# Will this change to a Trainium2 kernel pass its check?

The kernel runs 3 model parts in a row (retnet, t5enc, opt) on the 8 cores of one Trainium2 chip. It is written with Tile and Bass and kept as a source tree under src/, which a build step joins into one file. The check builds it, runs it in the instruction-level simulator with the race detector on, and compares the outputs with a reference. The source before the change passes.

## The change

~~~diff
--- a/src/common/gather.py
+++ b/src/common/gather.py
@@ -5,5 +5,6 @@
     out, slot = flat.rearrange("p (r f) -> p r f", r=CORES), env.exchange.slot()
     count = env.exchange.gather(out, mine.rearrange("p k t -> p (k t)"), slot)
     env.exchange.arrived(slot, count, out)
+    env.stream.yield_to(env.hidden[chunk.home])
     return Gathered(flat.rearrange("p (r k t) -> p r k t", r=CORES, k=KT), chunk)
 
--- a/src/common/loom.py
+++ b/src/common/loom.py
@@ -26,6 +26,9 @@
         for stage in stages:
             for us in stage:
                 self.step(us)
+    def some(self, stage, steps):
+        for _ in range(steps):
+            self.step(next(stage))
     def braid(self, *shares):
         live = [[0.0, total, stage] for stage, total in shares]
         while live:
--- a/src/common/stream.py
+++ b/src/common/stream.py
@@ -27,6 +27,7 @@
 class Stream:
     def __init__(self, env, loads):
         self.env, self.waiting, self.live, self.head, self.count = env, list(loads), [], 0, 0
+        self.behind = None
         self.lanes = [env.tc.alloc_semaphore(f"weights{i}") for i in range(LANES)]
     def room(self, need):
         if not self.live:
@@ -46,10 +47,17 @@
             self.issue(load)
             self.live.append(load)
     def issue(self, load):
-        lane = self.lanes[self.count % LANES]
+        nc, lane, tiles = self.env.nc, self.lanes[self.count % LANES], [load.tile]
         self.count += 1
-        with self.env.tc.tile_critical(name="weights", done={(lane, DONE): [load.tile]}):
-            self.env.nc.sync.dma_start(out=load.tile, in_=load.view()).then_inc(lane, DONE)
+        if self.behind is not None:
+            tiles.append(self.behind)
+        with self.env.tc.tile_critical(name="weights", done={(lane, DONE): tiles}):
+            if self.behind is not None:
+                nc.sync.keepalive_nop([nc.sync.lower_ap(self.behind)])
+            nc.sync.dma_start(out=load.tile, in_=load.view()).then_inc(lane, DONE)
+        self.behind = None
+    def yield_to(self, tile):
+        self.behind = tile
     def free(self, load):
         load.freed = True
         while self.live and self.live[0].freed:
--- a/src/common/vectors.py
+++ b/src/common/vectors.py
@@ -1,8 +1,8 @@
 from src.common.kinds import BF16, F32, P
 GROUPS = (
     ("retnet_g_a", 1, 16), ("retnet_g_m", 1, 16), ("t5enc_g_a", 1, 16), ("t5enc_g_m", 1, 16),
-    ("opt_g_a", 2, 16), ("opt_b_a", 2, 16),
-    ("opt_g_m", 2, 16), ("opt_b_m", 2, 16), ("opt_b_o", 2, 16), ("opt_b_down", 2, 16),
+    (None, 4, 16),
+    ("opt_g_a", 2, 16), ("opt_b_a", 2, 16), ("opt_g_m", 2, 16), ("opt_b_m", 2, 16), ("opt_b_o", 2, 16), ("opt_b_down", 2, 16),
     ("opt_b_up", 2, 8), ("opt_b_q", 2, 2), ("opt_b_k", 2, 2), ("opt_b_v", 2, 2),
 )
 class Vectors:
@@ -19,7 +19,7 @@
         nc.vector.memset(rows_in, 0.0)
         for name, layers, rows in GROUPS:
             first = self.where[name][0] - b * P
-            if 0 <= first < P:
+            if name and 0 <= first < P:
                 src = env.ins[name]
                 src = src.rearrange("l (m p) -> (l m) p", p=P) if layers > 1 else src.rearrange("(m p) -> m p", p=P)
                 nc.scalar.dma_start(out=rows_in[first : first + layers * rows, :], in_=src)
@@ -28,6 +28,10 @@
         turned = self.env.arena.bank(self.bank, [P, P], BF16)
         self.env.nc.tensor.transpose(turned, rows_in, self.env.const.identity)
         self.env.nc.vector.tensor_copy(self.cols[:, b * P : (b + 1) * P], turned)
+    def later(self, b):
+        rows_in = self.load(b)
+        yield 12.0
+        self.turn(b, rows_in)
     def get(self, name, layer=0):
         first, rows = self.where[name]
         return self.cols[:, first + layer * rows : first + (layer + 1) * rows]
--- a/src/retnet/ingest.py
+++ b/src/retnet/ingest.py
@@ -40,6 +40,7 @@
     for j in range(chunk.tiles):
         src = env.ins["retnet_x"][chunk.tile_cols(j), :].rearrange("(r t) f -> r t f", r=CORES)
         nc.gpsimd.dma_start(out=rows[j * GRAIN : (j + 1) * GRAIN, :], in_=src[bass.ds(pid, 1), :, :].rearrange("r t f -> (r t) f"))
+    yield 8.0
     turned = arena.bank(bank, [P, KT, chunk.own], BF16)
     for k in range(KT):
         nc.tensor.transpose(turned[:, k, :], rows[:, k * P : (k + 1) * P], env.const.identity[: chunk.own, : chunk.own])
--- a/src/retnet/layer.py
+++ b/src/retnet/layer.py
@@ -5,29 +5,28 @@
 from src.common.project_out import partial_sums
 from src.common.residual import streams
 from src.common.settle import to_hidden, to_layer
-from src.retnet import ingest, mlp, project, tables
+from src.retnet import ingest, mlp, project
 from src.retnet.config import CHUNKS, EPS
 from src.retnet.plan import VT, Buffers, Weights
 from src.retnet.retention import Retention
+from src.retnet.tables import Tables
 NORM_BANK, STAT_BANK, OUT_BANK = 7, 6, 6
 class Retnet:
     def __init__(self, env, weights):
         self.env, self.w, self.bufs = env, weights, Buffers(env)
         self.evac, self.x = Evac(env.nc), streams(env, CHUNKS)
-        self.turn = Banks(env.arena, (4, 5, 6))
+        self.turn, self.tables = Banks(env.arena, (4, 5, 6)), Tables(env, self.bufs)
         self.hidden, self.attention = [None, None], [None, None]
         self.first, self.second = [None, None], [None, None]
     def gain(self, name):
         return self.env.vectors.get(name)
-    def tables(self):
-        tables.rotation(self.env, self.bufs, self.turn)
-        tables.decay(self.env, self.bufs)
+    def own_stream(self):
+        for c in CHUNKS:
+            yield from ingest.own_rows(self.env, c, self.x[c.index], 7)
     def load_rows(self, c):
         return ingest.load_rows(self.env, c)
     def ingest(self, c, rows):
         self.hidden[c.index] = yield from ingest.normed(self.env, c, rows, self.gain("retnet_g_a"), self.turn, self.evac)
-    def own_rows(self, c):
-        return ingest.own_rows(self.env, c, self.x[c.index], 7)
     def project(self, c, part):
         h, banks, last = self.hidden[c.index], self.env.banks, c is CHUNKS[-1]
         if part in ("q", "k"):
--- a/src/retnet/tables.py
+++ b/src/retnet/tables.py
@@ -1,25 +1,30 @@
 from src.common.kinds import ACT, ALU, BF16, F32, I32, P
 from src.retnet.config import KEY_SCALE, TOKENS
-def rotation(env, bufs, banks):
-    nc = env.nc
-    for i, (name, out) in enumerate((("retnet_cos", bufs.cos), ("retnet_sin", bufs.sin))):
-        rows = env.arena.sbuf("att", [P, TOKENS // P, P], BF16, bufs.temp + i * 1536)
-        nc.scalar.dma_start(out=rows, in_=env.ins[name].rearrange("(n p) c -> p n c", p=P))
-        turned = banks.take([P, TOKENS], BF16)
-        for n in range(TOKENS // P):
-            nc.tensor.transpose(turned[:, n * P : (n + 1) * P], rows[:, n, :], env.const.identity)
-        nc.vector.tensor_copy(out, turned)
-def decay(env, bufs):
-    nc = env.nc
-    gap = env.arena.sbuf("att", [P, TOKENS], I32, bufs.temp)
-    nc.gpsimd.iota(gap, pattern=[[1, TOKENS]], base=0, channel_multiplier=-1)
-    wide = env.arena.sbuf("att", [P, TOKENS], F32, bufs.temp + 4 * TOKENS)
-    nc.vector.tensor_scalar(wide, gap, 0, None, op0=ALU.max)
-    rate = env.arena.sbuf("att", [P, 1], BF16, bufs.temp + 8 * TOKENS)
-    nc.scalar.dma_start(out=rate, in_=env.ins["retnet_log_decay"][:].partition_broadcast(P))
-    rate32 = env.arena.sbuf("att", [P, 1], F32, bufs.temp + 8 * TOKENS + 32)
-    nc.vector.tensor_copy(rate32, rate)
-    nc.scalar.activation(wide, wide, ACT.Exp, scale=rate32)
-    nc.vector.tensor_scalar(wide, wide, KEY_SCALE, None, op0=ALU.mult)
-    nc.gpsimd.affine_select(bufs.fade, wide, pattern=[[1, TOKENS]], compare_op=ALU.is_ge, fill=0.0, base=0, channel_multiplier=-1)
+class Tables:
+    def __init__(self, env, bufs):
+        self.env, self.bufs = env, bufs
+        tile = lambda shape, dtype, at: env.arena.sbuf("att", shape, dtype, bufs.temp + at)
+        self.rows = [tile([P, TOKENS // P, P], BF16, i * 1536) for i in range(2)]
+        self.gap, self.wide = tile([P, TOKENS], I32, 3072), tile([P, TOKENS], F32, 3072 + 4 * TOKENS)
+        self.rate, self.rate32 = tile([P, 1], BF16, 9216), tile([P, 1], F32, 9248)
+    def load(self):
+        nc, ins = self.env.nc, self.env.ins
+        for rows, name in zip(self.rows, ("retnet_cos", "retnet_sin")):
+            nc.scalar.dma_start(out=rows, in_=ins[name].rearrange("(n p) c -> p n c", p=P))
+        nc.scalar.dma_start(out=self.rate, in_=ins["retnet_log_decay"][:].partition_broadcast(P))
+        nc.gpsimd.iota(self.gap, pattern=[[1, TOKENS]], base=0, channel_multiplier=-1)
+    def rotation(self, banks):
+        nc = self.env.nc
+        for rows, out in zip(self.rows, (self.bufs.cos, self.bufs.sin)):
+            turned = banks.take([P, TOKENS], BF16)
+            for n in range(TOKENS // P):
+                nc.tensor.transpose(turned[:, n * P : (n + 1) * P], rows[:, n, :], self.env.const.identity)
+            nc.vector.tensor_copy(out, turned)
+    def decay(self):
+        nc, wide = self.env.nc, self.wide
+        nc.vector.tensor_scalar(wide, self.gap, 0, None, op0=ALU.max)
+        nc.vector.tensor_copy(self.rate32, self.rate)
+        nc.scalar.activation(wide, wide, ACT.Exp, scale=self.rate32)
+        nc.vector.tensor_scalar(wide, wide, KEY_SCALE, None, op0=ALU.mult)
+        nc.gpsimd.affine_select(self.bufs.fade, wide, pattern=[[1, TOKENS]], compare_op=ALU.is_ge, fill=0.0, base=0, channel_multiplier=-1)
 
--- a/src/schedule.py
+++ b/src/schedule.py
@@ -39,36 +39,35 @@
     ret = Retnet(env, weights[0])
     env.stream = Stream(env, [x for w in weights for x in w.loads])
     rows = [ret.load_rows(a)]
+    gains = vectors.load(0)
+    ret.tables.load()
     env.stream.pump(1)
     rows.append(ret.load_rows(b))
     env.stream.pump()
-    first = vectors.load(0)
-    vectors.turn(0, first)
+    vectors.turn(0, gains)
     loom.run(ret.ingest(a, rows[0]))
-    ret.tables()
+    ret.tables.rotation(ret.turn)
+    ret.tables.decay()
     loom.braid((ret.project(a, "q"), 6.3), (ret.ingest(b, rows[1]), 3.2))
-    loom.run(ret.project(a, "k"), ret.project(a, "v"), ret.project(a, "gate"))
     env.pid = env.nc.gpsimd.partition_id()
-    for c in LONG:
-        ret.own_rows(c)
-    for i in (1, 2):
-        vectors.turn(i, vectors.load(i))
-    loom.run(ret.scores(a), ret.project(b, "q"), ret.mix(a))
+    loom.spawn(ret.own_stream())
+    loom.run(ret.project(a, "k"))
+    loom.run(ret.project(a, "v"), ret.project(a, "gate"), ret.scores(a), ret.project(b, "q"), ret.mix(a))
     norm = loom.spawn(ret.head_norm(a))
-    loom.run(ret.project(b, "k"))
+    loom.run(ret.project(b, "k"), ret.project(b, "v"))
     loom.join(norm)
     loom.run(ret.project_out(a))
     to_a = loom.spawn(ret.settle(a))
-    loom.run(ret.project(b, "v"), ret.project(b, "gate"), ret.scores(b))
+    for i in (1, 2):
+        loom.spawn(vectors.later(i))
+    loom.run(ret.project(b, "gate"), ret.scores(b), ret.mix(b))
+    norm = loom.spawn(ret.head_norm(b))
     up = ret.up(a, loom.join(to_a))
-    loom.step(next(up))
-    loom.run(ret.mix(b))
-    norm = loom.spawn(ret.head_norm(b))
-    loom.run(up)
+    loom.some(up, 3)
     loom.join(norm)
     loom.run(ret.project_out(b))
     to_b = loom.spawn(ret.settle(b))
-    loom.run(ret.down(a))
+    loom.run(up, ret.down(a))
     done_a = loom.spawn(ret.finish(a))
     loom.run(ret.up(b, loom.join(to_b)), ret.down(b))
     done_b = loom.spawn(ret.finish(b))
@@ -85,28 +84,50 @@
     for part in "kv":
         loom.run(t5.project(b, hid, part, env.banks))
     loom.braid((t5.attend(a), 20), (t5.project(b, hid, "q", side), 6.3))
-    loom.run(t5.project_out(a, side))
+    attend = t5.attend(b)
+    out = t5.project_out(a, side)
+    for _ in range(8):
+        loom.some(out, 2)
+        loom.some(attend, 1)
     to_a = loom.spawn(t5.settle(a))
-    loom.run(t5.attend(b), t5.project_out(b, side))
+    loom.run(out, attend, t5.project_out(b, side))
     to_b = loom.spawn(t5.settle(b))
     loom.run(t5.gated(a, loom.join(to_a), env.banks), t5.down(a, env.banks))
     done_a = loom.spawn(t5.finish(a))
-    loom.run(t5.gated(b, loom.join(to_b), env.banks), t5.down(b, env.banks))
-    done_b = loom.spawn(t5.finish(b))
-    hidden = loom.join(done_a)
+    loom.run(t5.gated(b, loom.join(to_b), env.banks))
+    opt_layers(env, weights[1:], t5, done_a)
+def opt_layers(env, weights, t5, done):
+    loom = env.loom
+    a, b = SHORT
+    hidden = loom.join(done)
     bufs = opt_plan.Buffers(env)
-    for i in range(2):
-        hidden = opt_layer(env, Opt(env, i, weights[1 + i], t5.opt_x, bufs), hidden)
+    filler = t5.down(LONG[1], env.banks)
+    first, second = (Opt(env, i, weights[i], t5.opt_x, bufs) for i in range(2))
+    for part in "kvq":
+        loom.run(first.project(a, hidden[0], part))
+    loom.braid((first.attend(a), 8), (all_parts(first, b, hidden[1]), 6.3))
+    loom.run(first.project_out(a))
+    to_a = loom.spawn(first.settle(a))
+    loom.braid((first.attend(b), 4), (take(filler, 5), 5))
+    loom.run(first.project_out(b))
+    to_b = loom.spawn(first.settle(b))
+    loom.run(filler)
+    loom.spawn(t5.finish(LONG[1]))
+    hidden = mlp(loom, first, (to_a, to_b))
+    tasks = []
+    for c in SHORT:
+        loom.run(all_parts(second, c, loom.join(hidden[c.index])), second.attend(c), second.project_out(c))
+        tasks.append(loom.spawn(second.settle(c)))
+    mlp(loom, second, tasks)
     while loom.tasks:
         loom.join(loom.tasks[0])
-def opt_layer(env, opt, hidden):
-    loom, tasks = env.loom, []
-    for c in SHORT:
-        h = hidden[c.index] if not hasattr(hidden[c.index], "gen") else loom.join(hidden[c.index])
-        for part in "kvq":
-            loom.run(opt.project(c, h, part))
-        loom.run(opt.attend(c), opt.project_out(c))
-        tasks.append(loom.spawn(opt.settle(c)))
+def all_parts(opt, c, hidden):
+    for part in "kvq":
+        yield from opt.project(c, hidden, part)
+def take(stage, steps):
+    for _ in range(steps):
+        yield next(stage)
+def mlp(loom, opt, tasks):
     out = []
     for c in SHORT:
         loom.run(opt.up(c, loom.join(tasks[c.index])), opt.down(c))
~~~

## Review

The change reorders the schedule, turns the table loader into a class with its tiles built early, and adds a stream order on hidden tiles. What order of tasks does src/schedule.py hold before the change?

~~~text
$ cat -n src/schedule.py | sed -n '1,80p'
1	from contextlib import ExitStack
2	from src.common.arena import Arena, Banks
3	from src.common.boundary import SendRing
4	from src.common.consts import Consts
5	from src.common.env import Env
6	from src.common.exchange import Exchange
7	from src.common.kinds import BF16, CORES, ENGINES, KT, MODEL, P
8	from src.common.loom import Loom
9	from src.common.settle import Turn
10	from src.common.stream import Stream
11	from src.common.tokens import LONG, SHORT
12	from src.common.vectors import Vectors
13	from src.opt import plan as opt_plan
14	from src.opt.layer import Opt
15	from src.retnet import plan as retnet_plan
16	from src.retnet.layer import Retnet
17	from src.t5enc import plan as t5enc_plan
18	from src.t5enc.layer import T5enc
19	def run(tc, ins, outs):
20	    with ExitStack() as stack:
21	        arena = Arena(stack.enter_context(tc.sbuf_pool(name="arena", bufs=1)), stack.enter_context(tc.psum_pool(name="banks", bufs=1)))
22	        env = Env(tc, ins, outs, arena)
23	        flat = lambda name: arena.sbuf(name, [P, CORES * KT * 48], BF16)
24	        env.hidden, env.recv = [flat(f"hidden{c}") for c in range(2)], [flat(f"recv{c}") for c in range(2)]
25	        chunks = (LONG, LONG, SHORT)
26	        env.landing = [[env.nc.dram_tensor(f"rows{i}_{c.index}", [c.width, MODEL], BF16)[:, :] for c in chunks[i]] for i in range(3)]
27	        receives = [*env.hidden, *env.recv, *(t for pair in env.landing for t in pair)]
28	        env.exchange = stack.enter_context(Exchange(tc, receives, slots=80))
29	        stack.enter_context(tc.manual_schedule(engines=ENGINES))
30	        env.loom, env.turn, env.sends = Loom(), Turn(), SendRing(arena)
31	        env.banks = Banks(arena, (0, 1, 2, 3))
32	        program(env)
33	def program(env):
34	    loom = env.loom
35	    weights = [retnet_plan.Weights(env.ins), t5enc_plan.Weights(env.ins), *(opt_plan.Weights(env.ins, i) for i in range(2))]
36	    a, b = LONG
37	    env.const = Consts(env)
38	    env.vectors = vectors = Vectors(env, bank=7)
39	    ret = Retnet(env, weights[0])
40	    env.stream = Stream(env, [x for w in weights for x in w.loads])
41	    rows = [ret.load_rows(a)]
42	    env.stream.pump(1)
43	    rows.append(ret.load_rows(b))
44	    env.stream.pump()
45	    first = vectors.load(0)
46	    vectors.turn(0, first)
47	    loom.run(ret.ingest(a, rows[0]))
48	    ret.tables()
49	    loom.braid((ret.project(a, "q"), 6.3), (ret.ingest(b, rows[1]), 3.2))
50	    loom.run(ret.project(a, "k"), ret.project(a, "v"), ret.project(a, "gate"))
51	    env.pid = env.nc.gpsimd.partition_id()
52	    for c in LONG:
53	        ret.own_rows(c)
54	    for i in (1, 2):
55	        vectors.turn(i, vectors.load(i))
56	    loom.run(ret.scores(a), ret.project(b, "q"), ret.mix(a))
57	    norm = loom.spawn(ret.head_norm(a))
58	    loom.run(ret.project(b, "k"))
59	    loom.join(norm)
60	    loom.run(ret.project_out(a))
61	    to_a = loom.spawn(ret.settle(a))
62	    loom.run(ret.project(b, "v"), ret.project(b, "gate"), ret.scores(b))
63	    up = ret.up(a, loom.join(to_a))
64	    loom.step(next(up))
65	    loom.run(ret.mix(b))
66	    norm = loom.spawn(ret.head_norm(b))
67	    loom.run(up)
68	    loom.join(norm)
69	    loom.run(ret.project_out(b))
70	    to_b = loom.spawn(ret.settle(b))
71	    loom.run(ret.down(a))
72	    done_a = loom.spawn(ret.finish(a))
73	    loom.run(ret.up(b, loom.join(to_b)), ret.down(b))
74	    done_b = loom.spawn(ret.finish(b))
75	    t5enc_then_opt(env, weights[1:], ret.x, done_a, done_b)
76	def t5enc_then_opt(env, weights, x, done_a, done_b):
77	    loom = env.loom
78	    a, b = LONG
79	    t5 = T5enc(env, weights[0], x)
80	    side = Banks(env.arena, (6, 7))
~~~

The diff puts env.hidden in the done list of a weight load. How does the stream place, issue and free its loads?

~~~text
$ cat -n src/common/stream.py | sed -n '1,80p'
1	from src.common.arena import REGIONS
2	from src.common.kinds import BF16, P
3	RING_BYTES = dict(REGIONS)["ring"]
4	LANES = 10
5	DONE = 16
6	class Load:
7	    def __init__(self, src, cols):
8	        self.src, self.cols = src, cols
9	        self.k, self.width = src.shape[0] // P, cols.stop - cols.start
10	        self.nbytes = self.k * self.width * 2
11	        self.tile, self.at, self.freed = None, None, False
12	    def view(self):
13	        return self.src[:, self.cols].rearrange("(k p) c -> p k c", p=P)
14	class Panels:
15	    def __init__(self, src, width):
16	        self.width = width
17	        self.loads = [Load(src, slice(c, min(c + width, src.shape[1]))) for c in range(0, src.shape[1], width)]
18	    def column(self, k, m):
19	        i, c = divmod(m * P, self.width)
20	        return self.loads[i].tile[:, k, c : c + P]
21	    def last_of(self, m):
22	        i, c = divmod((m + 1) * P, self.width)
23	        if c == 0:
24	            return self.loads[i - 1]
25	        end = self.loads[-1].cols
26	        return self.loads[-1] if (m + 1) * P == end.stop else None
27	class Stream:
28	    def __init__(self, env, loads):
29	        self.env, self.waiting, self.live, self.head, self.count = env, list(loads), [], 0, 0
30	        self.lanes = [env.tc.alloc_semaphore(f"weights{i}") for i in range(LANES)]
31	    def room(self, need):
32	        if not self.live:
33	            return 0
34	        tail = self.live[0].at
35	        if self.head > tail:
36	            if self.head + need <= RING_BYTES:
37	                return self.head
38	            return 0 if need <= tail else None
39	        return self.head if self.head + need <= tail else None
40	    def pump(self, most=None):
41	        while self.waiting and most != 0 and (at := self.room(self.waiting[0].nbytes)) is not None:
42	            most = None if most is None else most - 1
43	            load = self.waiting.pop(0)
44	            load.at, self.head = at, at + load.nbytes
45	            load.tile = self.env.arena.sbuf("ring", [P, load.k, load.width], BF16, at)
46	            self.issue(load)
47	            self.live.append(load)
48	    def issue(self, load):
49	        lane = self.lanes[self.count % LANES]
50	        self.count += 1
51	        with self.env.tc.tile_critical(name="weights", done={(lane, DONE): [load.tile]}):
52	            self.env.nc.sync.dma_start(out=load.tile, in_=load.view()).then_inc(lane, DONE)
53	    def free(self, load):
54	        load.freed = True
55	        while self.live and self.live[0].freed:
56	            self.live.pop(0)
57	        self.pump()
58	    def used(self, panels, m, last):
59	        if last and (load := panels.last_of(m)):
60	            self.free(load)
~~~

The diff adds an unnamed group of 4 layers by 16 rows to the vector list. How does src/common/vectors.py place and load the rows?

~~~text
$ cat -n src/common/vectors.py | sed -n '1,50p'
1	from src.common.kinds import BF16, F32, P
2	GROUPS = (
3	    ("retnet_g_a", 1, 16), ("retnet_g_m", 1, 16), ("t5enc_g_a", 1, 16), ("t5enc_g_m", 1, 16),
4	    ("opt_g_a", 2, 16), ("opt_b_a", 2, 16),
5	    ("opt_g_m", 2, 16), ("opt_b_m", 2, 16), ("opt_b_o", 2, 16), ("opt_b_down", 2, 16),
6	    ("opt_b_up", 2, 8), ("opt_b_q", 2, 2), ("opt_b_k", 2, 2), ("opt_b_v", 2, 2),
7	)
8	class Vectors:
9	    def __init__(self, env, bank):
10	        self.env, self.bank, self.where, row = env, bank, {}, 0
11	        for name, layers, rows in GROUPS:
12	            self.where[name] = (row, rows)
13	            row += layers * rows
14	        self.blocks = -(-row // P)
15	        self.cols = env.const.carve.tile([P, self.blocks * P], F32)
16	    def load(self, b):
17	        nc, env = self.env.nc, self.env
18	        rows_in = env.const.carve.tile([P, P], BF16)
19	        nc.vector.memset(rows_in, 0.0)
20	        for name, layers, rows in GROUPS:
21	            first = self.where[name][0] - b * P
22	            if 0 <= first < P:
23	                src = env.ins[name]
24	                src = src.rearrange("l (m p) -> (l m) p", p=P) if layers > 1 else src.rearrange("(m p) -> m p", p=P)
25	                nc.scalar.dma_start(out=rows_in[first : first + layers * rows, :], in_=src)
26	        return rows_in
27	    def turn(self, b, rows_in):
28	        turned = self.env.arena.bank(self.bank, [P, P], BF16)
29	        self.env.nc.tensor.transpose(turned, rows_in, self.env.const.identity)
30	        self.env.nc.vector.tensor_copy(self.cols[:, b * P : (b + 1) * P], turned)
31	    def get(self, name, layer=0):
32	        first, rows = self.where[name]
33	        return self.cols[:, first + layer * rows : first + (layer + 1) * rows]
~~~

GROUPS now sums to 348 rows, still 3 blocks of 128, with opt_g_a moved from row 64 to row 128. Hazards so far: bank 7 shared by spawned tasks (vectors.later, own_stream), temp bytes of the early Tables, order of gather and weight load, the DONE list on hidden. Who takes banks or arena bytes in src?

~~~text
$ grep -rnE 'bank\(|Banks\(|_BANK|\.take\(|arena\.sbuf|carve|\.temp\b' src
src/retnet/layer.py:12:NORM_BANK, STAT_BANK, OUT_BANK = 7, 6, 6
src/retnet/layer.py:17:        self.turn = Banks(env.arena, (4, 5, 6))
src/retnet/layer.py:38:        self.attention[c.index] = Retention(self.env, c, self.bufs, Banks(self.env.arena, (4, 5)), STAT_BANK)
src/retnet/layer.py:49:        make = lambda x: Rms(self.env, x, c.own, self.gain("retnet_g_m"), None, EPS, NORM_BANK)
src/retnet/layer.py:61:            return [(c, lambda: Rms(env, x, c.own, self.gain("t5enc_g_a"), None, EPS, NORM_BANK))]
src/retnet/layer.py:62:        return to_layer(env, self.second[c.index], x, None, 0, norms, OUT_BANK)
src/retnet/ingest.py:13:        rows.append(env.arena.sbuf(region, [P, MODEL], BF16, at + j * 4096))
src/retnet/ingest.py:18:    stat = arena.sbuf("norm", [P, 4, count], F32, chunk.index * 64)
src/retnet/ingest.py:20:        junk, total = arena.sbuf("norm", [P, MODEL], BF16, 1024 + j % 2 * 4096), stat[:, 0, j : j + 1]
src/retnet/ingest.py:31:        turned = banks.take([P, chunk.width], BF16)
src/retnet/ingest.py:39:    rows = arena.sbuf("norm", [chunk.own, MODEL], BF16, 9216)
src/retnet/ingest.py:43:    turned = arena.bank(bank, [P, KT, chunk.own], BF16)
src/retnet/tables.py:6:        rows = env.arena.sbuf("att", [P, TOKENS // P, P], BF16, bufs.temp + i * 1536)
src/retnet/tables.py:8:        turned = banks.take([P, TOKENS], BF16)
src/retnet/tables.py:14:    gap = env.arena.sbuf("att", [P, TOKENS], I32, bufs.temp)
src/retnet/tables.py:16:    wide = env.arena.sbuf("att", [P, TOKENS], F32, bufs.temp + 4 * TOKENS)
src/retnet/tables.py:18:    rate = env.arena.sbuf("att", [P, 1], BF16, bufs.temp + 8 * TOKENS)
src/retnet/tables.py:20:    rate32 = env.arena.sbuf("att", [P, 1], F32, bufs.temp + 8 * TOKENS + 32)
src/retnet/mlp.py:8:        bank = banks.take([P, chunk.width], F32)
src/retnet/project.py:10:        bank = banks.take([P, chunk.width], F32)
src/retnet/project.py:18:    temp = [arena.sbuf("att", [P, chunk.width], F32, bufs.temp + i * 1536) for i in range(4)]
src/retnet/project.py:31:        bank = banks.take([P, VALUE], F32)
src/retnet/project.py:37:        stat = env.arena.sbuf("att", [P, 2], F32, bufs.temp + 6144 + n * 32)
src/retnet/project.py:38:        wide = env.arena.sbuf("att", [P, VALUE], F32, bufs.temp + 6400 + n % 2 * 2048)
src/retnet/project.py:45:        bank = banks.take([P, chunk.width], F32)
src/retnet/plan.py:24:        self.temp = att.at
src/retnet/plan.py:26:        self.squares = self.temp
src/retnet/retention.py:17:            bank = self.banks.take([P, chunk.width], F32)
src/retnet/retention.py:19:            faded = self.env.arena.sbuf("att", [P, chunk.width], BF16, bufs.rows + r * 768)
src/retnet/retention.py:26:        self.square = arena.sbuf("att", [P, VT, chunk.width], BF16, bufs.squares)
src/retnet/retention.py:27:        self.gated = arena.sbuf("send", [P, VT, chunk.width], F32, 0)
src/retnet/retention.py:30:            bank = self.banks.take([P, chunk.width], F32)
src/retnet/retention.py:39:        var = arena.bank(self.stat_bank, [P, chunk.width], F32)
src/retnet/retention.py:41:        safe, scratch, scale = (arena.sbuf("send", [P, chunk.width], F32, 6144 + i * 1536) for i in range(3))
src/schedule.py:23:        flat = lambda name: arena.sbuf(name, [P, CORES * KT * 48], BF16)
src/schedule.py:31:        env.banks = Banks(arena, (0, 1, 2, 3))
src/schedule.py:80:    side = Banks(env.arena, (6, 7))
src/common/norm.py:11:        return self.env.arena.sbuf("norm", shape, dtype, at)
src/common/norm.py:17:        mean = self.env.arena.bank(self.bank, [P, self.own], F32)
src/common/outputs.py:6:    rows = env.arena.sbuf("norm", [own, MODEL], BF16, ROWS)
(80 lines in all)
~~~

The own_rows function gains a yield of 8.0 between its loads and its transposes. What do the functions of src/retnet/ingest.py allocate and write?

~~~text
$ cat -n src/retnet/ingest.py | sed -n '1,60p'
1	from concourse import bass
2	from src.common.hidden import Local
3	from src.common.kinds import ACT, ALU, BF16, CORES, F32, KT, MODEL, P
4	from src.common.loom import pe_us
5	from src.common.rsqrt import rsqrt
6	from src.common.tokens import GRAIN
7	from src.retnet.config import EPS
8	ROWS_AT = (("send", 0), ("act", 18432))
9	def load_rows(env, chunk):
10	    rows = []
11	    for j in range(chunk.tiles):
12	        region, at = ROWS_AT[chunk.index]
13	        rows.append(env.arena.sbuf(region, [P, MODEL], BF16, at + j * 4096))
14	        env.nc.sync.dma_start(out=rows[j], in_=env.ins["retnet_x"][chunk.tile_cols(j), :])
15	    return rows
16	def normed(env, chunk, rows, gain, banks, evac):
17	    nc, arena, count = env.nc, env.arena, chunk.tiles
18	    stat = arena.sbuf("norm", [P, 4, count], F32, chunk.index * 64)
19	    for j, x in enumerate(rows):
20	        junk, total = arena.sbuf("norm", [P, MODEL], BF16, 1024 + j % 2 * 4096), stat[:, 0, j : j + 1]
21	        if j % 2:
22	            nc.vector.scalar_tensor_tensor(junk, x, 1.0, x, op0=ALU.mult, op1=ALU.mult, accum_out=total)
23	        else:
24	            nc.scalar.activation(junk, x, ACT.Square, accum_out=total)
25	    nc.vector.tensor_scalar(stat[:, 1, :], stat[:, 0, :], 1.0 / MODEL, EPS, op0=ALU.mult, op1=ALU.add)
26	    rsqrt(nc, stat[:, 2, :], stat[:, 1, :], stat[:, 3, :])
27	    for j, x in enumerate(rows):
28	        nc.vector.tensor_scalar(x, x, stat[:, 2, j : j + 1], None, op0=ALU.mult)
29	    out = env.hidden[chunk.index].rearrange("p (k t) -> p k t", k=KT)
30	    for k in range(KT):
31	        turned = banks.take([P, chunk.width], BF16)
32	        for j in range(count):
33	            nc.tensor.transpose(turned[:, j * P : (j + 1) * P], rows[j][:, k * P : (k + 1) * P], env.const.identity)
34	        evac.scaled(out[:, k, :], turned, gain[:, k : k + 1])
35	        yield pe_us(count, P)
36	    return Local(out, chunk)
37	def own_rows(env, chunk, x, bank):
38	    nc, arena, pid = env.nc, env.arena, env.pid
39	    rows = arena.sbuf("norm", [chunk.own, MODEL], BF16, 9216)
40	    for j in range(chunk.tiles):
41	        src = env.ins["retnet_x"][chunk.tile_cols(j), :].rearrange("(r t) f -> r t f", r=CORES)
42	        nc.gpsimd.dma_start(out=rows[j * GRAIN : (j + 1) * GRAIN, :], in_=src[bass.ds(pid, 1), :, :].rearrange("r t f -> (r t) f"))
43	    turned = arena.bank(bank, [P, KT, chunk.own], BF16)
44	    for k in range(KT):
45	        nc.tensor.transpose(turned[:, k, :], rows[:, k * P : (k + 1) * P], env.const.identity[: chunk.own, : chunk.own])
46	    nc.vector.tensor_copy(x, turned)
~~~

Tables offsets: temp plus 3072, 6144 and 9216 end at temp plus 9252; own rows sit in norm from byte 9216. The stream part is open. What does the gather function do before the new line, and which tile does chunk.home name?

~~~text
$ cat -n src/common/gather.py | sed -n '1,20p'
1	from src.common.hidden import Gathered
2	from src.common.kinds import CORES, KT
3	def gather(env, chunk, mine):
4	    flat = chunk.buffer(env.hidden)
5	    out, slot = flat.rearrange("p (r f) -> p r f", r=CORES), env.exchange.slot()
6	    count = env.exchange.gather(out, mine.rearrange("p k t -> p (k t)"), slot)
7	    env.exchange.arrived(slot, count, out)
8	    return Gathered(flat.rearrange("p (r k t) -> p r k t", r=CORES, k=KT), chunk)
~~~

The retnet norm uses bank 7, and vectors.turn now takes bank 7 from a spawned task. Does Rms in src/common/norm.py hold its bank over a yield?

~~~text
$ cat -n src/common/norm.py | sed -n '1,60p'
1	from src.common.kinds import ACT, ALU, BF16, F32, KT, P
2	from src.common.mm import chain
3	from src.common.rsqrt import rsqrt
4	SQ, SCALED, OUT, SCALE = 4096, 5632, 8704, 10240
5	class Norm:
6	    def __init__(self, env, x, own, gain, bias, eps, bank):
7	        self.env, self.x, self.own, self.gain, self.bias, self.eps, self.bank = env, x, own, gain, bias, eps, bank
8	        self.narrow = self.tile([P, KT, own], BF16, SQ)
9	        self.wide = self.tile([P, KT, own], F32, SCALED)
10	    def tile(self, shape, dtype, at):
11	        return self.env.arena.sbuf("norm", shape, dtype, at)
12	    def column(self, col, rows=slice(0, KT)):
13	        return col[:, rows].unsqueeze(2).broadcast_to([P, rows.stop - rows.start, self.own])
14	    def row(self, row):
15	        return row.unsqueeze(1).broadcast_to([P, KT, self.own])
16	    def average(self):
17	        mean = self.env.arena.bank(self.bank, [P, self.own], F32)
18	        chain(self.env.nc, mean, [(self.env.const.mean_model, self.narrow[:, k, :]) for k in range(KT)])
19	        return mean
20	    def scale_of(self, mean):
21	        v, scratch, out = (self.tile([P, self.own], F32, SCALE + i * 192) for i in range(3))
22	        self.env.nc.vector.tensor_scalar(v, mean, self.eps, None, op0=ALU.add)
23	        rsqrt(self.env.nc, out, v, scratch)
24	        return out
25	class Rms(Norm):
26	    def group(self, rows):
27	        nc = self.env.nc
28	        nc.scalar.activation(self.narrow[:, rows, :], self.x[:, rows, :], ACT.Square)
29	        nc.vector.tensor_tensor(self.wide[:, rows, :], self.x[:, rows, :], self.column(self.gain, rows), ALU.mult)
30	    def finish(self):
31	        yield 0.6
32	        scale = self.scale_of(self.average())
33	        out = self.tile([P, KT, self.own], BF16, OUT)
34	        self.env.nc.vector.tensor_tensor(out, self.wide, self.row(scale), ALU.mult)
35	        return out
36	class LayerNorm(Norm):
37	    def group(self, rows):
38	        self.env.nc.scalar.activation(self.narrow[:, rows, :], self.x[:, rows, :], ACT.Copy)
39	    def finish(self):
40	        nc = self.env.nc
41	        yield 0.5
42	        nc.vector.tensor_tensor(self.wide, self.x, self.row(self.average()), ALU.subtract)
43	        nc.scalar.activation(self.narrow, self.wide, ACT.Square)
44	        nc.vector.tensor_tensor(self.wide, self.wide, self.column(self.gain), ALU.mult)
45	        yield 1.0
46	        scale = self.scale_of(self.average())
47	        nc.vector.tensor_tensor(self.wide, self.wide, self.row(scale), ALU.mult)
48	        out = self.tile([P, KT, self.own], BF16, OUT)
49	        nc.vector.tensor_tensor(out, self.wide, self.column(self.bias), ALU.add)
50	        return out
~~~

After yield_to, the stream critical section names two tiles in its done list, one read through keepalive_nop. Which pages in docs describe the done list of a critical section and keepalive_nop?

~~~text
$ grep -rnE 'tile_critical|keepalive|done=|manual_schedule' docs
(library or docs, not printed)
~~~

Bank 7 is taken and filled without a yield in average. The documentation grep points to docs/trainium-docs/programming-models/02-tile.md lines 80 to 195 for sections with done. Which waits does Tile add at the entry, and when is a tile finished that the body reads?

~~~text
$ cat -n docs/trainium-docs/programming-models/02-tile.md | sed -n '116,192p'
(library or docs, not printed)
~~~

The page says that code after the section which depends on how the body used a listed tile waits for the value given for that tile. Boundary receives matter for tasks spawned side by side. Which yields, banks and send buffers does src/common/boundary.py use?

~~~text
$ cat -n src/common/boundary.py | sed -n '1,70p'
1	from src.common.kinds import ALU, BF16, CORES, F32, KT, P
2	SEND_BYTES = 15360
3	FLIGHT_US = 4.0
4	class SendRing:
5	    def __init__(self, arena):
6	        self.arena, self.at = arena, 0
7	    def take(self, per, own):
8	        need = CORES * per * own * 2
9	        if self.at + need > SEND_BYTES:
10	            self.at = 0
11	        tile = self.arena.sbuf("send", [P, CORES, per, own], BF16, self.at)
12	        self.at += need
13	        return tile
14	class Boundary:
15	    def __init__(self, env, chunk, groups):
16	        self.env, self.chunk, self.groups, self.per = env, chunk, groups, KT // groups
17	        self.size = self.per * chunk.own
18	        whole, step = chunk.buffer(env.recv), CORES * self.size
19	        self.recv = [whole[:, g * step : (g + 1) * step].rearrange("p (r f) -> p r f", r=CORES) for g in range(groups)]
20	        self.slots = [env.exchange.slot() for _ in range(groups)]
21	        self.counts, self.sent = [0] * groups, [None] * groups
22	    def buffer(self):
23	        return self.env.sends.take(self.per, self.chunk.own)
24	    def send(self, g, tile):
25	        self.counts[g] = self.env.exchange.scatter(self.recv[g], tile.rearrange("p s i t -> p s (i t)"), self.slots[g])
26	        self.sent[g] = self.env.loom.clock
27	    def rows(self, g):
28	        return slice(g * self.per, (g + 1) * self.per)
29	    def add_to(self, x, bias, after):
30	        for g in range(self.groups):
31	            while self.sent[g] is None:
32	                yield 0.2
33	            yield max(0.0, self.sent[g] + FLIGHT_US - self.env.loom.clock)
34	            self.add_group(g, x, bias)
35	            if after:
36	                after(self.rows(g))
37	            yield 0.3
38	    def add_group(self, g, x, bias):
39	        nc, own, recv = self.env.nc, self.chunk.own, self.recv[g]
40	        self.env.exchange.arrived(self.slots[g], self.counts[g], recv)
41	        part = self.env.arena.sbuf("norm", [P, 4, self.size], F32, 0)
42	        nc.vector.tensor_tensor(part, recv[:, 0:4, :], recv[:, 4:8, :], ALU.add)
43	        nc.vector.tensor_tensor(part[:, 0:2, :], part[:, 0:2, :], part[:, 2:4, :], ALU.add)
44	        nc.vector.tensor_tensor(part[:, 0, :], part[:, 0, :], part[:, 1, :], ALU.add)
45	        mine = x[:, self.rows(g), :]
46	        nc.vector.tensor_tensor(mine, mine, part[:, 0, :].rearrange("p (k t) -> p k t", t=own), ALU.add)
47	        if bias is not None:
48	            cols = bias[:, self.rows(g)].unsqueeze(2).broadcast_to([P, self.per, own])
49	            nc.vector.tensor_tensor(mine, mine, cols, ALU.add)
~~~

The t5enc order changes: attend of chunk b is interleaved with project_out of chunk a, and the side banks are 6 and 7. Which banks and buffers does src/t5enc/layer.py use?

~~~text
$ cat -n src/t5enc/layer.py | sed -n '1,70p'
1	from src.common import heads
2	from src.common.boundary import Boundary
3	from src.common.kinds import F32, KT, P
4	from src.common.mm import Evac
5	from src.common.norm import LayerNorm, Rms
6	from src.common.project_out import partial_sums
7	from src.common.settle import to_hidden, to_layer
8	from src.common.tokens import GRAIN, SHORT
9	from src.opt.config import EPS as OPT_EPS
10	from src.t5enc import attend, bias, mlp
11	from src.t5enc.config import CHUNKS, EPS, HIDDEN, SCALE
12	from src.t5enc.plan import Buffers
13	NORM_BANK, OUT_BANK = 7, 7
14	class T5enc:
15	    def __init__(self, env, weights, x):
16	        self.env, self.w, self.x, self.bufs = env, weights, x, Buffers(env)
17	        self.evac, self.opt_x = Evac(env.nc), [None, None]
18	        self.first, self.second = [None, None], [None, None]
19	        bias.load(env, self.bufs)
20	        self.soft = attend.softmax(env, self.bufs)
21	    def project(self, c, hidden, part, banks):
22	        last, h = c is CHUNKS[-1], self.bufs.heads
23	        if part == "q":
24	            return heads.queries(self.env, self.w.q, hidden, h, SCALE, None, banks, last)
25	        if part == "k":
26	            return heads.keys(self.env, self.w.k, hidden, h, None, banks, last)
27	        return heads.values(self.env, self.w.v, hidden, h, None, banks, 7, last)
28	    def attend(self, c):
29	        return attend.attend(self.env, c, self.bufs, self.soft, self.evac)
30	    def project_out(self, c, banks):
31	        self.first[c.index] = b = Boundary(self.env, c, 4)
32	        acts = [self.bufs.mix[c.index][:, e, :] for e in range(2)]
33	        return partial_sums(self.env, self.w.o, acts, b, banks, self.evac, c is CHUNKS[-1])
34	    def settle(self, c):
35	        make = lambda x: Rms(self.env, x, c.own, self.env.vectors.get("t5enc_g_m"), None, EPS, NORM_BANK)
36	        return to_hidden(self.env, self.first[c.index], self.x[c.index], None, make)
37	    def gated(self, c, hidden, banks):
38	        return mlp.gated(self.env, self.w, hidden, self.bufs, banks, c is CHUNKS[-1])
39	    def down(self, c, banks):
40	        self.second[c.index] = b = Boundary(self.env, c, 4)
41	        acts = [self.bufs.hid[c.index][:, e, :] for e in range(HIDDEN // P)]
42	        return partial_sums(self.env, self.w.down, acts, b, banks, self.evac, c is CHUNKS[-1])
43	    def finish(self, c):
44	        return to_layer(self.env, self.second[c.index], self.x[c.index], None, 1, self.opt_norms if c.index == 0 else lambda y: [], OUT_BANK)
45	    def opt_norms(self, y):
46	        env, out = self.env, []
47	        for s in SHORT:
48	            x = self.opt_x[s.index] = env.arena.sbuf("resid", [P, KT, s.own], F32, s.index * 2048)
49	            env.nc.vector.tensor_copy(x, y[:, :, s.first_tile * GRAIN : s.first_tile * GRAIN + s.own])
50	            gain, shift = (env.vectors.get(f"opt_{v}_a", 0) for v in "gb")
51	            out.append((s, lambda s=s, x=x: LayerNorm(env, x, s.own, gain, shift, OPT_EPS, NORM_BANK)))
52	        return out
~~~

t5 down for chunk b now runs after opt_plan.Buffers. The widths, homes and at offsets of the chunks decide recv and hidden overlaps. What do the four chunks name?

~~~text
$ cat -n src/common/tokens.py | sed -n '1,30p'
1	from src.common.kinds import CORES, KT, P
2	GRAIN = P // CORES
3	class Chunk:
4	    def __init__(self, index, first_tile, tiles, home, at=0):
5	        self.index, self.first_tile, self.tiles, self.home, self.at = index, first_tile, tiles, home, at
6	        self.first, self.width, self.own = first_tile * P, tiles * P, tiles * GRAIN
7	    def buffer(self, homes):
8	        return homes[self.home][:, self.at : self.at + KT * self.width]
9	    @property
10	    def cols(self):
11	        return slice(self.first, self.first + self.width)
12	    def tile_cols(self, j):
13	        return slice(self.first + j * P, self.first + (j + 1) * P)
14	LONG = (Chunk(0, 0, 3, 0), Chunk(1, 3, 3, 1))
15	SHORT = (Chunk(0, 0, 2, 0), Chunk(1, 2, 1, 0, 2 * P * KT))
16	def owner_order(ap, tiles):
17	    return ap.rearrange("p (s j t) -> p j s t", s=CORES, j=tiles)
18	def natural_order(ap, tiles):
19	    return ap.rearrange("p (j s t) -> p j s t", s=CORES, j=tiles)
~~~

Both SHORT chunks have home 0, LONG chunk b home 1, so recv1 of the late t5enc down stays apart. Open: the bank numbers of the opt attention, Heads, and the handshake code. Does the check of the changed kernel agree with a pass?

## Verdict

1. The change moves table loads, own rows and vector blocks 1 and 2 earlier or into tasks, interleaves t5enc and opt, and puts weight loads behind gathers.
2. Tables: tiles start at temp plus 0, 1536, 3072, 6144, 9216 and 9248, apart from each other. Their users precede project q, which reuses temp.
3. Vectors: the groups sum to 348 rows, 3 blocks as before, and no group straddles a block. The gains of block 0 are turned first. Bank 7 is claimed and used without a yield in turn, own_rows and average.
4. Late t5enc down(b): its recv is recv1 by home 1, while both SHORT chunks use recv0. opt_x[1] at 2048 with own 16 takes 1024 bytes, ending at 3072.
5. The largest risk is yield_to: the sync queue now waits for the gather. The wait points to work written earlier, on each core alike, and the page has later code wait for the listed value where it depends on the section's use of hidden, so likely no cycle. The handshake code stays unread and open.
6. The opt attention banks were not read; likely banks apart from 0 to 3. Weighed as open, the kernel likely passes.

Forecast: passes.

## The check

~~~text
tile_stack_retnet_t5enc_opt.py: 43 modules, 1382 lines
Relative error of output 0 in the simulator: 5.062e-03
Relative error of output 1 in the simulator: 6.643e-03
Relative error of output 2 in the simulator: 8.049e-03
1 passed
~~~

## What the pass rests on

The changed kernel passed, with all three outputs within 8.1e-3. Left open were the act bytes of Heads and how late t5enc down(b) stays apart from the opt buffers. How large are the tiles of Heads, and which of them does it write at construction?

~~~text
$ cat -n src/common/heads.py | sed -n '1,60p'
1	from src.common.kinds import ACT, ALU, BF16, F32, KT, P
2	from src.common.loom import pe_us
3	from src.common.mm import chain
4	from src.common.tokens import natural_order
5	HEADS, WIDTH = 4, 64
6	PAIRS = HEADS // 2
7	class Heads:
8	    def __init__(self, env, carve, tokens):
9	        self.q = [carve.tile([P, tokens], BF16) for _ in range(HEADS)]
10	        self.k = [carve.tile([P, tokens], BF16) for _ in range(PAIRS)]
11	        self.v = carve.tile([P, tokens // P, HEADS * WIDTH], BF16)
12	        self.v_flat = [carve.tile([P, 384], BF16) for _ in range(PAIRS)]
13	        self.pending = []
14	        for h, q in enumerate(self.q):
15	            env.nc.gpsimd.memset(q[half(h + 1), :], 0.0)
16	def half(h):
17	    return slice(h % 2 * WIDTH, h % 2 * WIDTH + WIDTH)
18	def project(env, panels, hidden, m, banks, last):
19	    chunk = hidden.chunk
20	    bank = banks.take([P, chunk.width], F32)
21	    chain(env.nc, natural_order(bank, chunk.tiles), [(panels.column(k, m), hidden.natural(k)) for k in range(KT)])
22	    env.stream.used(panels, m, last)
23	    return bank
24	def queries(env, panels, hidden, heads, scale, bias, banks, last):
25	    for m in range(PAIRS):
26	        bank = project(env, panels, hidden, m, banks, last)
27	        for h in (2 * m, 2 * m + 1):
28	            rows, out = half(h), heads.q[h][half(h), hidden.chunk.cols]
29	            add = 0.0 if bias is None else bias[rows, m : m + 1]
30	            env.nc.vector.tensor_scalar(out, bank[rows, :], add, scale, op0=ALU.add, op1=ALU.mult)
31	        yield pe_us(KT, hidden.chunk.width)
32	def keys(env, panels, hidden, heads, bias, banks, last):
33	    for m in range(PAIRS):
34	        bank = project(env, panels, hidden, m, banks, last)
35	        out = heads.k[m][:, hidden.chunk.cols]
36	        if bias is None:
37	            env.nc.scalar.activation(out, bank, ACT.Copy)
38	        else:
39	            env.nc.scalar.activation(out, bank, ACT.Identity, bias=bias[:, m : m + 1])
40	        yield pe_us(KT, hidden.chunk.width)
41	def values(env, panels, hidden, heads, bias, banks, turn_bank, last):
42	    nc, chunk = env.nc, hidden.chunk
43	    for m in range(PAIRS):
44	        bank = project(env, panels, hidden, m, banks, last)
45	        flat = heads.v_flat[m][:, : chunk.width]
46	        if bias is None:
47	            nc.vector.tensor_copy(flat, bank)
48	        else:
49	            nc.vector.tensor_scalar(flat, bank, bias[:, m : m + 1], None, op0=ALU.add)
50	        yield pe_us(KT, chunk.width)
51	    heads.pending.append(env.loom.spawn(turn_values(env, chunk, heads, turn_bank)))
52	def turn_values(env, chunk, heads, turn_bank):
53	    nc = env.nc
54	    yield 0.8
55	    for j in range(chunk.tiles):
56	        turned = env.arena.bank(turn_bank, [P, PAIRS, P], BF16)
57	        for m in range(PAIRS):
58	            nc.tensor.transpose(turned[:, m, :], heads.v_flat[m][:, j * P : (j + 1) * P], env.const.identity)
59	        nc.scalar.activation(heads.v[:, chunk.first_tile + j, :], turned.rearrange("p m e -> p (m e)"), ACT.Copy)
60	        yield 0.6
~~~

The act sum also needs the hidden widths. Which HIDDEN, TOKENS and bank numbers do src/opt and src/t5enc set?

~~~text
$ grep -rnE 'HIDDEN|TOKENS|_banks=|^(KT|MODEL)|PAIRS' src
src/retnet/config.py:3:TOKENS = 768
src/retnet/config.py:6:HIDDEN = 512
src/retnet/tables.py:2:from src.retnet.config import KEY_SCALE, TOKENS
src/retnet/tables.py:7:        self.rows = [tile([P, TOKENS // P, P], BF16, i * 1536) for i in range(2)]
src/retnet/tables.py:8:        self.gap, self.wide = tile([P, TOKENS], I32, 3072), tile([P, TOKENS], F32, 3072 + 4 * TOKENS)
src/retnet/tables.py:15:        nc.gpsimd.iota(self.gap, pattern=[[1, TOKENS]], base=0, channel_multiplier=-1)
src/retnet/tables.py:19:            turned = banks.take([P, TOKENS], BF16)
src/retnet/tables.py:20:            for n in range(TOKENS // P):
src/retnet/tables.py:29:        nc.gpsimd.affine_select(self.bufs.fade, wide, pattern=[[1, TOKENS]], compare_op=ALU.is_ge, fill=0.0, base=0, channel_multiplier=-1)
src/retnet/mlp.py:4:from src.retnet.config import HIDDEN
src/retnet/mlp.py:7:    for m in range(HIDDEN // P):
src/retnet/plan.py:4:from src.retnet.config import CHUNKS, TOKENS, VALUE
src/retnet/plan.py:5:VT, TILES = VALUE // P, TOKENS // P
src/retnet/plan.py:15:        pair = lambda: [act.tile([P, TOKENS], BF16) for _ in range(2)]
src/retnet/plan.py:18:        self.gate = act.tile([P, VT, TOKENS], BF16)
src/retnet/plan.py:22:        self.cos, self.sin = att.tile([P, TOKENS], BF16), att.tile([P, TOKENS], BF16)
src/retnet/plan.py:23:        self.fade = att.tile([P, TOKENS], F32)
src/common/kinds.py:10:MODEL = 2048
src/common/kinds.py:11:KT = MODEL // P
src/common/heads.py:6:PAIRS = HEADS // 2
src/common/heads.py:10:        self.k = [carve.tile([P, tokens], BF16) for _ in range(PAIRS)]
src/common/heads.py:12:        self.v_flat = [carve.tile([P, 384], BF16) for _ in range(PAIRS)]
src/common/heads.py:25:    for m in range(PAIRS):
src/common/heads.py:33:    for m in range(PAIRS):
src/common/heads.py:43:    for m in range(PAIRS):
src/common/heads.py:56:        turned = env.arena.bank(turn_bank, [P, PAIRS, P], BF16)
src/common/heads.py:57:        for m in range(PAIRS):
src/opt/config.py:3:TOKENS = 384
src/opt/config.py:5:HIDDEN = 1024
src/opt/layer.py:9:from src.opt.config import CHUNKS, EPS, HIDDEN, LAYERS, SCALE
src/opt/layer.py:40:        acts = [self.bufs.hid[c.index][:, e, :] for e in range(HIDDEN // P)]
src/opt/mlp.py:4:from src.opt.config import HIDDEN
src/opt/mlp.py:7:    for m in range(HIDDEN // P):
src/opt/plan.py:2:from src.common.heads import PAIRS, Heads
src/opt/plan.py:5:from src.opt.config import CHUNKS, HIDDEN, TOKENS
src/opt/plan.py:15:        self.heads = Heads(env, act, TOKENS)
src/opt/plan.py:16:        self.mix = [act.tile([P, PAIRS, c.width], BF16) for c in CHUNKS]
src/opt/plan.py:17:        self.hid = [act.tile([P, HIDDEN // P, c.width], BF16) for c in CHUNKS]
src/opt/attend.py:5:from src.opt.config import TOKENS
src/opt/attend.py:7:    return Softmax(env, bufs.heads, 0, TOKENS, score_banks=(4, 5), turn_banks=(6,), mix_bank=7, last_bank=6)
(56 lines in all)
~~~

For two tiles on shared bytes of one pool, what does the Tile page say about offset, released tiles and later use of the older tile?

~~~text
$ grep -rnE 'offset=|overlap|released|tile slot' docs/trainium-docs/programming-models/02-tile.md
(library or docs, not printed)
~~~

Heads of opt takes 3072 plus 1536 plus 1536 plus 1536, or 7680 bytes; with mix 1536 and hid 6144 it ends at 15360. Heads and mix of t5enc take 13824 plus 3072, so its hid starts at 16896. The early opt buffers rest on that gap. What does the check say when they start at 15360 instead?

The opt buffers are written while t5enc down of LONG chunk b still reads the hid tile of that chunk. They stay apart since the opt tiles end at byte 15360 of act and the t5enc hid tiles start at 16896. With the carve moved to 15360, v_flat lies at 21504 to 23040, likely on hid[1]. Its write must wait for the last matmul of down(b), but the PE transposes of v_flat stand ahead of those matmuls in the manual order. The build should find this circle of waits.

~~~diff
--- a/src/opt/plan.py
+++ b/src/opt/plan.py
@@ -11,7 +11,7 @@
         self.loads = [x for w in (self.q, self.k, self.v, self.o, self.up, self.down) for x in w.loads]
 class Buffers:
     def __init__(self, env):
-        act = Carve(env.arena, "act")
+        act = Carve(env.arena, "act", 15360)
         self.heads = Heads(env, act, TOKENS)
         self.mix = [act.tile([P, PAIRS, c.width], BF16) for c in CHUNKS]
         self.hid = [act.tile([P, HIDDEN // P, c.width], BF16) for c in CHUNKS]
~~~

Deadlock at the build: the Tile scheduler reports core 0 waiting for a tile slot, with the opt v_flat tile waiting for the release of the t5enc hid tile of chunk b. The simulator does not run.

~~~text
tile_stack_retnet_t5enc_opt.py: 43 modules, 1382 lines
E   concourse.bass_interp.DeadlockException: Deadlock detected!
E   Tile t670_4857 (needed by I-4920, InstTensorScalarPtr from src/common/heads.py:49) is waiting for a slot of tag 't670' (without tag= or offset=, a tile's tag is its name) of pool 'arena' (bufs=1); live tiles on the bytes of that tag's free slots: t342_2359.
E   If tiles on the same bytes must be live at the same time, give one of them other bytes, for example with offset= or a larger ring window.
Core 0 deadlocked waiting for tile slot t670_4857 (space=SB, bytes=98304, tag=Some("t670_arena_95")) in I-4920
(cores stuck: [0]; every core's waits and its program are in check.log)
1 failed
~~~

## Why

The change builds opt_plan.Buffers in src/schedule.py before t5enc down of LONG chunk b, and opt project and attend of chunk a come ahead of its first step. In act, the opt tiles end at byte 15360 and the t5enc hid tiles start at 16896; this kernel passed. With only the opt carve moved to 15360, the build deadlocked: t670, needed by the write at src/common/heads.py:49 (v_flat), waited for bytes on which t342 was live. That t342 is hid of chunk b is likely; the output names neither the hid tile nor the PE order. The runs do not isolate yield_to, the vector blocks or the table tiles. In these runs, opt tiles on bytes apart from the t5enc hid tiles held, and a v_flat tile on a still live tile's bytes, in the interleaved order, failed at the build.

Read before the verdict: src/schedule.py:1-80, src/common/stream.py:1-80, src/common/vectors.py:1-50, src/retnet/ingest.py:1-60, src/common/gather.py:1-20, src/common/norm.py:1-60, docs/trainium-docs/programming-models/02-tile.md:116-192, src/common/boundary.py:1-70, src/t5enc/layer.py:1-70, src/common/tokens.py:1-30.
